# Will this change to a Trainium2 kernel pass its check?

The kernel runs 3 model parts in a row (amd135, samvit, qwen05) on the 8 cores of one Trainium2 chip. It is written with Tile and Bass and kept as a source tree under src/, which a build step joins into one file. The check builds it, runs it in the instruction-level simulator with the race detector on, and compares the outputs with a reference. The source before the change passes.

## The change

~~~diff
--- a/src/amd135/mlp.py
+++ b/src/amd135/mlp.py
@@ -54,7 +54,7 @@
             if 4 * r + j >= 2:
                 a.wait_ge(s.hid, 4 * r + j - 1)
             if j == 2:
-                a.wait_ge(s.rx, r + 1)
+                a.wait_ge(s.rx, 16 * r + 16)
             over = (t.stat[:, 1:2], t.rB[:])[j // 2]
             a.activation(t.sg[:, j % 2], t.bank(2 * (j % 2)), ACT.Silu, scale=over).then_inc(s.sg, 1)
         if j:
--- a/src/common/arena.py
+++ b/src/common/arena.py
@@ -55,8 +55,9 @@
     ("kn", [4, 1024], BF, "@kg"),
     ("kpos", [4, 8, P], BF, "@vg"),
     ("xq", [896], BF, "@kg+8192"),
-    ("pgh", [8, 14], BF, "@kg+10240"),
-    ("pgx", [8, 14], F32, "@kg+10496"),
+    ("pgh", [8, 14], BF, "@pT+6208"),
+    ("pgx", [8, 14], F32, "@vg+8192"),
+    ("pgt", [8, P], BF, "@kg+9984"),
     ("yq", [8, 112], F32, "@kt"),
     ("qx", [7, 2], F32, "@pT"),
     ("qa", [7, 2], F32, "@pT+64"),
@@ -79,6 +80,7 @@
     ("qo", [7, 2], BF, "@pT+2432"),
     ("ph", [7, 2], BF, "@pT+2496"),
     ("px", [7, 2], F32, "@pT+2560"),
+    ("pt", [P], BF, "@pT+5952"),
     ("sq", [80], BF, "@pT+2624"),
     ("hq", [80], BF, "@pT+2816"),
     ("yp", [112], F32, "@pT+3008"),
--- a/src/common/halves.py
+++ b/src/common/halves.py
@@ -6,7 +6,7 @@
     jobs = [(flat(t.hB), flat(t.hT), s.hx, 8)]
     if rms:
         k.pool.wait_ge(s.rs, 2 * i + 2)
-        jobs.append((t.rB[:], t.stat[:, 1:2], s.rx, 1))
+        jobs.append((t.rB[:], t.stat[:, 1:2], s.rx, 16))
     k.pool.wait_ge(s.ht, 4 * i + 4)
     sends.to_neighbour(k, jobs, s.lhx)
 def send_part(k, i):
--- a/src/common/sends.py
+++ b/src/common/sends.py
@@ -1,11 +1,10 @@
 from src.common.kinds import CORES
 from src.common.routes import NODE, rank, route
-ENGINES = 4
-def to_rank0(k, dst, src, arrived, left):
+def to_rank0(k, dst, src, arrived, left, engines):
     for arm in k.pool.switch_core_id(n=NODE):
-        k.pool.remote_dma(dst(rank(arm)), src, remote_sem=arrived, local_sem=left, **route(arm, 0, ENGINES))
+        k.pool.remote_dma(dst(rank(arm)), src, remote_sem=arrived, local_sem=left, **route(arm, 0, engines))
         if rank(arm):
-            k.pool.sem_inc(arrived, ENGINES * CORES)
+            k.pool.sem_inc(arrived, engines * CORES)
 def to_pair(k, dst, src, arrived, left):
     for arm in k.pool.switch_core_id(n=NODE):
         r = rank(arm)
--- a/src/qwen05/finish.py
+++ b/src/qwen05/finish.py
@@ -4,18 +4,18 @@
     k.pool.memset(k.t.yq[:], 0.0).then_inc(k.s.qg, 1)
 def emit(k):
     t, s, v = k.t, k.s, k.dve
-    v.wait_ge(s.y2a, 32)
+    v.wait_ge(s.y2a, 64)
     v.tensor_reduce(t.ys[:], t.yq[:].rearrange("p r n -> p n r"), X, ALU.add).then_inc(s.qd, 1)
-    v.wait_ge(s.qd, 26)
+    v.wait_ge(s.qd, 28)
     v.wait_ge(s.pgb, 16)
     x = t.pgx[:].rearrange("p r (c b) -> p c r b", b=2)
     y = t.ys[:].rearrange("p (c r b) -> p c r b", c=CHUNKS, b=2)
     v.tensor_tensor(t.yb[:].rearrange("p c (r b) -> p c r b", b=2), y, x, ALU.add).then_inc(s.qd, 1)
-    k.pe.wait_ge(s.qd, 27)
+    k.pe.wait_ge(s.qd, 29)
     for c in range(CHUNKS):
         last = k.pe.transpose(t.bank16(7)[0:16, 128 * c : 128 * c + 128], t.yb[:, c], t.eye[:, 0])
     last.then_inc(s.qp, 1)
-    v.wait_ge(s.qp, 13)
-    src = t.bank16(7)[0:16, 0:896].rearrange("t (c p) -> t c p", c=CHUNKS)
-    v.tensor_copy(t.yo[0:16, :].rearrange("t (p c) -> t c p", c=CHUNKS), src).then_inc(s.qd, 1)
+    v.wait_ge(s.qp, 15)
+    src = t.bank16(7)[0:16, 0:896].rearrange("t (c p) -> t p c", c=CHUNKS)
+    v.tensor_copy(t.yo[0:16, :].rearrange("t (p c) -> t p c", c=CHUNKS), src).then_inc(s.qd, 1)
 
--- a/src/qwen05/mlp.py
+++ b/src/qwen05/mlp.py
@@ -7,7 +7,7 @@
     t, s, pe = k.t, k.s, k.pe
     for n in (FIRST_LOAD + 4, FIRST_LOAD + 5):
         pe.wait_ge(s.ld[n % 10], 32 * (n // 10 + 1))
-    pe.wait_ge(s.pga, 16)
+    pe.wait_ge(s.qd, 25)
     for i, name in enumerate(("gate", "up")):
         for j, (h0, hn) in enumerate(BLOCKS):
             out = t.bank(4 + i)[0:hn, 16 * j : 16 * j + 16].rearrange("p (r b) -> p r b", b=2)
@@ -17,7 +17,7 @@
     last.then_inc(s.qp, 1)
 def gates(k):
     t, s = k.t, k.s
-    k.act.wait_ge(s.qp, 11)
+    k.act.wait_ge(s.qp, 13)
     for rows, cols in ((128, slice(0, 64)), (96, slice(64, 80))):
         last = k.act.activation(t.sq[0:rows, cols], t.bank(4)[0:rows, cols], ACT.Silu)
     last.then_inc(s.qa, 1)
@@ -27,7 +27,7 @@
     last.then_inc(s.qd, 1)
 def down(k):
     t, s, pe = k.t, k.s, k.pe
-    pe.wait_ge(s.qd, 24)
+    pe.wait_ge(s.qd, 26)
     for m in range(CHUNKS):
         out = t.bank(6)[:, 16 * m : 16 * m + 16]
         for j, (_, hn) in enumerate(BLOCKS):
@@ -35,8 +35,8 @@
             lhsT = k.t.ring[0:hn, n % 10, first + m : first + m + 890 : 7]
             last = pe.matmul(out, lhsT, t.hq[0:hn, 16 * j : 16 * j + 16], start=j == 0, stop=j == 4)
     last.then_inc(s.qp, 1)
-    k.dve.wait_ge(s.qp, 12)
+    k.dve.wait_ge(s.qp, 14)
     k.dve.tensor_copy(t.yp[:], t.bank(6)[:, 0:112]).then_inc(s.qd, 1)
-    k.pool.wait_ge(s.qd, 25)
-    sends.to_rank0(k, lambda r: t.yq[:, r], t.yp[:], s.y2a, s.ly2)
+    k.pool.wait_ge(s.qd, 27)
+    sends.to_rank0(k, lambda r: t.yq[:, r], t.yp[:], s.y2a, s.ly2, 8)
 
--- a/src/qwen05/out.py
+++ b/src/qwen05/out.py
@@ -16,7 +16,18 @@
     k.dve.tensor_tensor(t.px[:], t.qx[:], out, ALU.add).then_inc(s.qd, 1)
 def gather(k):
     t, s = k.t, k.s
-    k.pool.wait_ge(s.qd, 23)
-    exchange.gather(k, t.pgh[:], t.ph[:].rearrange("p c b -> p (c b)"), s.pga, s.lpg)
-    exchange.gather(k, t.pgx[:], t.px[:].rearrange("p c b -> p (c b)"), s.pgb, s.lpg)
+    flat = lambda ap: ap[:].rearrange("p c b -> p (c b)")
+    k.pe.wait_ge(s.qd, 23)
+    k.pe.transpose(t.bank16(1)[0:14, 0:128], flat(t.ph), t.eye[:, 0]).then_inc(s.qp, 1)
+    k.dve.wait_ge(s.qp, 11)
+    k.dve.tensor_copy(t.pt[0:14], t.bank16(1)[0:14, 0:128]).then_inc(s.qd, 1)
+    k.pool.wait_ge(s.qd, 24)
+    exchange.gather(k, t.pgt[0:14], t.pt[0:14], s.pga, s.lpg)
+    exchange.gather(k, t.pgx[:], flat(t.px), s.pgb, s.lpg)
+    k.pe.wait_ge(s.pga, 16)
+    for r in range(8):
+        last = k.pe.transpose(t.bank16(3)[:, 14 * r : 14 * r + 14], t.pgt[0:14, r], t.eye[0:14, 0, 0:14])
+    last.then_inc(s.qp, 1)
+    k.dve.wait_ge(s.qp, 12)
+    k.dve.tensor_copy(t.pgh[:].rearrange("p r n -> p (r n)"), t.bank16(3)[:, 0:112]).then_inc(s.qd, 1)
 
--- a/src/samvit/finish.py
+++ b/src/samvit/finish.py
@@ -8,5 +8,5 @@
     t, s = k.t, k.s
     k.pool.wait_ge(s.x, X0 + 2)
     sends.deal(k, t.xq[0:4], t.xb[:], s.hq, s.lhq)
-    sends.to_rank0(k, lambda r: k.y1_all[:, r], t.xb[:], s.y1a, s.ly1)
+    sends.to_rank0(k, lambda r: k.y1_all[:, r], t.xb[:], s.y1a, s.ly1, 4)
 
--- a/src/samvit/swap.py
+++ b/src/samvit/swap.py
@@ -9,5 +9,5 @@
 def send_input(k):
     t, s = k.t, k.s
     k.pool.wait_ge(s.xa, 16)
-    sends.to_rank0(k, lambda r: k.y0_all[:, r], t.xs[:], s.y0a, s.ly0)
+    sends.to_rank0(k, lambda r: k.y0_all[:, r], t.xs[:], s.y0a, s.ly0, 4)
 
--- a/src/schedule.py
+++ b/src/schedule.py
@@ -25,7 +25,7 @@
 xs brow hank turn mnew tabT vrow gains hank32 cs2 tq tabB kn hB rB pr po"""
 SAMVIT = "ring eye vecs brow hank x xb hT kT vA qT mE mT pT rs4 mix mixT hid hidT stat lnst xs kp vp kn kpos xq hB pr po"
 QWEN05 = """ring eye vecs turn ones ones32 mnew stat kpos xq pgh pgx yq qx qa qs qm qh qk qc qg qn vt ma mb mc nm d28 qw qwn rq qo
-ph px sq hq yp ys yb yo"""
+ph px pt pgt sq hq yp ys yb yo"""
 def first_meeting(k):
     t, nc = k.t, k.nc
     nc.gpsimd.memset(t.knock[:], 0.0)
@@ -126,7 +126,7 @@
         halves.residual(k, sam_config.ROUND, k.t.xb[:])
         sam_finish.hand_over(k)
         k.sp.wait_ge(s.y0a, 32)
-        for sem, n in ((s.lpk, 16), (s.lpv, 16), (s.ly0, 4), (s.ly1, 4), (s.lhx, 26), (s.lpx, 48)):
+        for sem, n in ((s.lpk, 16), (s.lpv, 16), (s.ly0, 4), (s.ly1, 4), (s.lhx, 56), (s.lpx, 48)):
             k.pool.wait_ge(sem, n)
         k.close((s.dn, 6), (s.po, 3), (s.x, 7))
 def qwen05(k):
@@ -150,12 +150,12 @@
         q_mlp.gates(k)
         q_mlp.down(k)
         q_finish.emit(k)
-        for sem, n in ((s.lpg, 32), (s.ly2, 4)):
+        for sem, n in ((s.lpg, 32), (s.ly2, 8)):
             k.pool.wait_ge(sem, n)
         for arm in k.pool.switch_core_id(n=128):
             if arm.logical % 8 == 0:
                 k.pool.wait_ge(s.lhq, 16)
-        k.close((s.qp, 13), (s.qa, 3), (s.qd, 28))
+        k.close((s.qp, 15), (s.qa, 3), (s.qd, 30))
 def run(k):
     nc = k.nc
     k.y1_all = nc.dram_tensor("y1_all", [P, CORES, 768], BF)
~~~

## Review

The diff moves pgh and pgx, adds pt and pgt, changes DMA engine counts and rx thresholds, and shifts qp and qd counts. This look asks where the arena places each tile and which tiles share bytes with the moved ones.

~~~text
$ cat -n src/common/arena.py | sed -n '1,80p'
1	from concourse import mybir
2	from src.common.kinds import BF, F32, P
3	BYTES = {BF: 2, F32: 4}
4	RING, SLOT = 10, 6144
5	ROWS = [
6	    ("ring", [RING, SLOT], BF, None),
7	    ("kg", [8, 768], BF, None),
8	    ("vg", [8, 780], BF, None),
9	    ("kt", [6, 1024], BF, None),
10	    ("eye", [3, P], BF, None),
11	    ("mask", [8, 64], BF, None),
12	    ("maskw", [2, P], BF, None),
13	    ("vecs", [96], F32, None),
14	    ("brow", [768], BF, None),
15	    ("cs", [4, 32], F32, None),
16	    ("csr", [4, 32], F32, None),
17	    ("hank", [2, 6, 256], BF, None),
18	    ("turn", [5, P], BF, None),
19	    ("ones", [P], BF, None),
20	    ("ones32", [P], F32, None),
21	    ("mnew", [14], BF, None),
22	    ("tabT", [640], F32, None),
23	    ("vrow", [P], BF, None),
24	    ("gains", [76], BF, None),
25	    ("x", [768], F32, None),
26	    ("xb", [768], BF, None),
27	    ("hT", [6, P], BF, None),
28	    ("ra", [768], BF, None),
29	    ("rb", [768], BF, None),
30	    ("kr", [768], BF, None),
31	    ("qr", [768], BF, None),
32	    ("kT", [6, P], BF, None),
33	    ("vA", [12, 65], BF, None),
34	    ("qT", [6, P], BF, None),
35	    ("mE", [3, 66], BF, None),
36	    ("mL", [6], BF, None),
37	    ("mT", [3, P], BF, None),
38	    ("pT", [4, 2, 512], BF, None),
39	    ("rs4", [3, 4], F32, None),
40	    ("mix", [768], BF, None),
41	    ("mixT", [6, P], BF, None),
42	    ("sg", [2, 512], BF, "@pT"),
43	    ("hid", [2, 768], BF, "@pT+4096"),
44	    ("hidT", [24, P], BF, None),
45	    ("stat", [16], F32, None),
46	    ("lnst", [16], F32, None),
47	    ("hank32", [6, 352], BF, "@hidT"),
48	    ("hB", [6, P], BF, "@kr"),
49	    ("rB", [1], F32, None),
50	    ("pr", [768], F32, "@mix"),
51	    ("po", [768], F32, "@ra"),
52	    ("xs", [768], BF, "@qr"),
53	    ("kp", [2, 768], BF, "@kt"),
54	    ("vp", [2, 780], BF, "@kt+3072"),
55	    ("kn", [4, 1024], BF, "@kg"),
56	    ("kpos", [4, 8, P], BF, "@vg"),
57	    ("xq", [896], BF, "@kg+8192"),
58	    ("pgh", [8, 14], BF, "@kg+10240"),
59	    ("pgx", [8, 14], F32, "@kg+10496"),
60	    ("yq", [8, 112], F32, "@kt"),
61	    ("qx", [7, 2], F32, "@pT"),
62	    ("qa", [7, 2], F32, "@pT+64"),
63	    ("qs", [7, 2], F32, "@pT+128"),
64	    ("qm", [8], F32, "@pT+192"),
65	    ("qh", [7, 2], BF, "@pT+256"),
66	    ("qk", [9, 2], BF, "@pT+320"),
67	    ("qc", [30], F32, "@pT+384"),
68	    ("qg", [14, 2], BF, "@pT+512"),
69	    ("qn", [2], BF, "@pT+576"),
70	    ("vt", [P], BF, "@pT+640"),
71	    ("ma", [28], F32, "@pT+896"),
72	    ("mb", [28], F32, "@pT+1024"),
73	    ("mc", [28], BF, "@pT+1152"),
74	    ("nm", [1], F32, "@pT+1216"),
75	    ("d28", [28], BF, "@pT+1280"),
76	    ("qw", [2, 224], BF, "@pT+1344"),
77	    ("qwn", [2, 14], BF, "@pT+2240"),
78	    ("rq", [28], F32, "@pT+2304"),
79	    ("qo", [7, 2], BF, "@pT+2432"),
80	    ("ph", [7, 2], BF, "@pT+2496"),
~~~

This look asks how the remaining arena entries and the placement code resolve an anchor such as @pT+6208 and what checks overlap.

~~~text
$ cat -n src/common/arena.py | sed -n '81,160p'
81	    ("px", [7, 2], F32, "@pT+2560"),
82	    ("sq", [80], BF, "@pT+2624"),
83	    ("hq", [80], BF, "@pT+2816"),
84	    ("yp", [112], F32, "@pT+3008"),
85	    ("ys", [112], F32, "@pT+3456"),
86	    ("yb", [7, 16], BF, "@pT+3904"),
87	    ("yo", [896], BF, "@pT+4160"),
88	    ("tabA", [384], F32, "@hidT"),
89	    ("tabB", [512], F32, "@mix"),
90	    ("tq", [1], F32, "@mix+2048"),
91	    ("cs2", [2, 32], BF, None),
92	    ("knock", [16], BF, None),
93	    ("knocks", [8, 16], BF, None),
94	]
95	BANKS = 8
96	class Arena:
97	    def __init__(self, nc):
98	        size, at = {}, {}
99	        top = 0
100	        for name, shape, kind, place in ROWS:
101	            n = BYTES[kind]
102	            for d in shape:
103	                n *= d
104	            size[name] = n
105	            if place is None:
106	                at[name] = top
107	                top += -(-n // 64) * 64
108	            else:
109	                host, _, more = place[1:].partition("+")
110	                at[name] = at[host] + int(more or 0)
111	        base = -(-nc.sbuf_base // 64) * 64
112	        self.slab = nc.alloc_sbuf_tensor("arena", [P, top + base - nc.sbuf_base], mybir.dt.uint8)
113	        self.names = [row[0] for row in ROWS]
114	        for name, shape, kind, _ in ROWS:
115	            setattr(self, name, nc.alloc_sbuf_tensor_at(name, [P, *shape], kind, offset=base + at[name]))
116	        self.pairs = [nc.alloc_psum_tensor(f"pair{i}", [P, 1024], F32) for i in range(BANKS // 2)]
117	    def bank(self, i):
118	        return self.pairs[i // 2][:, 512 * (i % 2) : 512 * (i % 2) + 512]
119	    def bank16(self, i):
120	        return self.bank(i).bitcast(BF)
121	    def pair(self, i):
122	        return self.pairs[i]
~~~

The arena gives fixed offsets without an overlap check: yo ends at pT+5952, xq at kg+9984 and kpos at vg+8192. Hazards: shared bytes, PSUM banks 1 and 3, rx and y2a counts, PE order. The diff changes waits on lhx and ly2. This look asks which rounds the phases run and what the closing waits are in the second half of the schedule.

~~~text
$ cat -n src/schedule.py | sed -n '81,160p'
81	                consts.spread_bias(k)
82	            attend.emit(k, r)
83	            weight = lambda c, r=r: stream.row(k, *plan.narrow(r, plan.WO + c), 768)
84	            out.product(k, r, 0, weight)
85	            out.turn(k, r, 1)
86	            out.turned(k, r, 1)
87	            out.product(k, r, 1, weight)
88	            out.residual(k, r)
89	            if r == 1:
90	                gather.release(k)
91	            norm.rms(k, 2 * r + 1, 2 * r + 1, consts.gain(k, 12 + 6 * r), EPS)
92	            halves.swap_rows(k, r, True)
93	            if r == 1:
94	                consts.build_later(k)
95	            mlp.emit(k, r)
96	            halves.send_part(k, r)
97	            halves.residual(k, r, k.t.xb[:] if r == LAYERS - 1 else k.t.x[:])
98	        finish.hand_over(k, 2 * LAYERS)
99	        for sem, n in ((s.lk, 48 * LAYERS), (s.lv, 16 * LAYERS), (s.crl, 16)):
100	            k.pool.wait_ge(sem, n)
101	        k.pool.wait_ge(s.lxa, 16)
102	        k.close((s.dn, 4), (s.po, 2), (s.x, 4))
103	def samvit(k):
104	    s = k.s
105	    tensors = k.used(SAMVIT) + [k.y0_all[:, :, :], k.y1_all[:, :, :]]
106	    with k.tc.tile_critical(done=k.ended(tensors, (s.ep, s.ea, s.ev, s.eg, s.es))):
107	        feed_more(k)
108	        norm.layer(k, sam_config.NORM, 0, (s.xa, 16), k.t.xs, sam_config.G_A, sam_config.B_A, sam_config.EPS)
109	        sam_finish.begin(k)
110	        sam_qkv.products(k)
111	        sam_qkv.leave(k)
112	        swap.keys_and_values(k)
113	        swap.send_input(k)
114	        cache.turn(k)
115	        sam_attend.emit(k)
116	        weight = lambda i: stream.row(k, *sam_plan.narrow(sam_plan.WO + i), 768)
117	        out.product(k, sam_config.ROUND, 0, weight, (sam_qkv.bias(k, sam_config.B_O), k.t.brow))
118	        out.turn(k, sam_config.ROUND, 1)
119	        out.turned(k, sam_config.ROUND, 1)
120	        out.product(k, sam_config.ROUND, 1, weight)
121	        out.residual(k, sam_config.ROUND)
122	        norm.layer(k, sam_config.NORM + 1, 1, (s.x, sam_config.X0 + 1), k.t.x, sam_config.G_M, sam_config.B_M, sam_config.EPS)
123	        halves.swap_rows(k, sam_config.ROUND, False)
124	        sam_mlp.emit(k)
125	        halves.send_part(k, sam_config.ROUND)
126	        halves.residual(k, sam_config.ROUND, k.t.xb[:])
127	        sam_finish.hand_over(k)
128	        k.sp.wait_ge(s.y0a, 32)
129	        for sem, n in ((s.lpk, 16), (s.lpv, 16), (s.ly0, 4), (s.ly1, 4), (s.lhx, 26), (s.lpx, 48)):
130	            k.pool.wait_ge(sem, n)
131	        k.close((s.dn, 6), (s.po, 3), (s.x, 7))
132	def qwen05(k):
133	    t, s = k.t, k.s
134	    tensors = k.used(QWEN05)
135	    with k.tc.tile_critical(done=k.ended(tensors, (s.ep, s.ea, s.ev, s.eg, s.es))):
136	        begin.emit(k)
137	        q_norm.emit(k, t.qx[:], q_config.G_A, t.qh[:], 1, 1, 0)
138	        q_finish.clear(k)
139	        q_qkv.products(k)
140	        q_qkv.turns(k)
141	        q_scores.products(k)
142	        q_scores.maxima(k)
143	        q_scores.weights(k)
144	        q_mix.products(k)
145	        q_mix.leave(k)
146	        q_out.product(k)
147	        q_norm.emit(k, t.px[:], q_config.G_M, t.ph[:], 9, 19, 3)
148	        q_out.gather(k)
149	        q_mlp.products(k)
150	        q_mlp.gates(k)
151	        q_mlp.down(k)
152	        q_finish.emit(k)
153	        for sem, n in ((s.lpg, 32), (s.ly2, 4)):
154	            k.pool.wait_ge(sem, n)
155	        for arm in k.pool.switch_core_id(n=128):
156	            if arm.logical % 8 == 0:
157	                k.pool.wait_ge(s.lhq, 16)
158	        k.close((s.qp, 13), (s.qa, 3), (s.qd, 28))
159	def run(k):
160	    nc = k.nc
~~~

The diff passes 8 and 4 engines into route. This look asks how route builds the transfer arguments and which engine counts it accepts.

~~~text
$ cat -n src/common/routes.py | sed -n '1,70p'
1	from concourse.libnrt import get_dma_mask_from_physical, logical_to_physical_core_id
2	from src.common.kinds import CORES
3	NODE = 128
4	def rank(arm):
5	    return arm.logical % CORES
6	def route(arm, target, engines, skip=0):
7	    base = arm.logical - rank(arm)
8	    here = logical_to_physical_core_id(arm.logical, arm.node_id_4, trn_type="TRN2")
9	    there = logical_to_physical_core_id(base + target, arm.node_id_4, trn_type="TRN2")
10	    free = get_dma_mask_from_physical(here, there)
11	    bits = [e for e in range(16) if free >> e & 1][skip : skip + engines]
12	    assert len(bits) == engines and here // CORES == there // CORES
13	    return dict(pid=there % CORES, routing_id=arm.pa.rid, dma_engine_mask=sum(1 << e for e in bits))
~~~

route asserts that enough engines are free for the pair of cores, and the to_rank0 call for yq now asks for 8. Still open are the engine counts: routes.py gives each engine of a route one bit in a mask. This look asks what halves.py orders before and after the exchange of hT and the scale.

~~~text
$ cat -n src/common/halves.py | sed -n '1,50p'
1	from src.common import sends
2	from src.common.kinds import ALU
3	def swap_rows(k, i, rms):
4	    t, s = k.t, k.s
5	    flat = lambda ap: ap[:].rearrange("p c n -> p (c n)")
6	    jobs = [(flat(t.hB), flat(t.hT), s.hx, 8)]
7	    if rms:
8	        k.pool.wait_ge(s.rs, 2 * i + 2)
9	        jobs.append((t.rB[:], t.stat[:, 1:2], s.rx, 1))
10	    k.pool.wait_ge(s.ht, 4 * i + 4)
11	    sends.to_neighbour(k, jobs, s.lhx)
12	def send_part(k, i):
13	    t, s = k.t, k.s
14	    k.act.wait_ge(s.dn, 2 * i + 1)
15	    k.act.copy(t.po[:], t.pair(2)[:, 0:768]).then_inc(s.po, 1)
16	    k.pool.wait_ge(s.po, i + 1)
17	    sends.to_neighbour(k, [(t.pr[:], t.po[:], s.px, 16)], s.lpx)
18	def residual(k, i, out):
19	    t, s, v = k.t, k.s, k.dve
20	    v.wait_ge(s.px, 16 * i + 16)
21	    v.tensor_tensor(t.x[:], t.x[:], t.pr[:], ALU.add).then_inc(s.xr, 1)
22	    v.wait_ge(s.dn, 2 * i + 2)
23	    v.wait_ge(s.xr, i + 1)
24	    v.tensor_tensor(out, t.x[:], t.pair(0)[:, 0:768], ALU.add).then_inc(s.x, 1)
~~~

Counts of qp and qd shift in the diff. This look asks for increments and waits on qp, qd and qa in src.

~~~text
$ grep -rnE 's\.(qp|qd|qa)\b' src
src/qwen05/mix.py:9:    pe.wait_ge(s.qa, 2)
src/qwen05/mix.py:26:    last.then_inc(s.qp, 1)
src/qwen05/mix.py:29:    v.wait_ge(s.qp, 8)
src/qwen05/mix.py:30:    v.reciprocal(t.rq[0:64], t.bank(0)[0:64, 0:28]).then_inc(s.qd, 1)
src/qwen05/mix.py:31:    v.wait_ge(s.qd, 17)
src/qwen05/mix.py:37:    last.then_inc(s.qd, 1)
src/qwen05/norm.py:6:    v.wait_ge(s.qd, dve)
src/qwen05/norm.py:7:    v.tensor_tensor(t.qs[:], x, x, ALU.mult).then_inc(s.qd, 1)
src/qwen05/norm.py:8:    v.tensor_tensor(t.qa[:], x, g, ALU.mult).then_inc(s.qd, 1)
src/qwen05/norm.py:9:    k.pe.wait_ge(s.qd, dve + 1)
src/qwen05/norm.py:11:    k.pe.matmul(sums, t.ones32[:], t.qs[:].rearrange("p c b -> p (c b)"), start=True, stop=True).then_inc(s.qp, 1)
src/qwen05/norm.py:12:    v.wait_ge(s.qp, pe + 1)
src/qwen05/norm.py:13:    v.tensor_reduce(t.qm[:, 0:2], sums.rearrange("p (c b) -> p b c", b=2), X, ALU.add).then_inc(s.qd, 1)
src/qwen05/norm.py:14:    k.pool.wait_ge(s.qd, dve + 3)
src/qwen05/norm.py:20:    v.tensor_tensor(out, t.qa[:], r, ALU.mult).then_inc(s.qd, 1)
src/qwen05/mlp.py:17:    last.then_inc(s.qp, 1)
src/qwen05/mlp.py:20:    k.act.wait_ge(s.qp, 11)
src/qwen05/mlp.py:23:    last.then_inc(s.qa, 1)
src/qwen05/mlp.py:24:    k.dve.wait_ge(s.qa, 3)
src/qwen05/mlp.py:27:    last.then_inc(s.qd, 1)
src/qwen05/mlp.py:30:    pe.wait_ge(s.qd, 24)
src/qwen05/mlp.py:37:    last.then_inc(s.qp, 1)
src/qwen05/mlp.py:38:    k.dve.wait_ge(s.qp, 12)
src/qwen05/mlp.py:39:    k.dve.tensor_copy(t.yp[:], t.bank(6)[:, 0:112]).then_inc(s.qd, 1)
src/qwen05/mlp.py:40:    k.pool.wait_ge(s.qd, 25)
src/qwen05/finish.py:8:    v.tensor_reduce(t.ys[:], t.yq[:].rearrange("p r n -> p n r"), X, ALU.add).then_inc(s.qd, 1)
src/qwen05/finish.py:9:    v.wait_ge(s.qd, 26)
src/qwen05/finish.py:13:    v.tensor_tensor(t.yb[:].rearrange("p c (r b) -> p c r b", b=2), y, x, ALU.add).then_inc(s.qd, 1)
src/qwen05/finish.py:14:    k.pe.wait_ge(s.qd, 27)
src/qwen05/finish.py:17:    last.then_inc(s.qp, 1)
src/qwen05/finish.py:18:    v.wait_ge(s.qp, 13)
src/qwen05/finish.py:20:    v.tensor_copy(t.yo[0:16, :].rearrange("t (p c) -> t c p", c=CHUNKS), src).then_inc(s.qd, 1)
src/qwen05/begin.py:8:    last.then_inc(s.qp, 1)
src/qwen05/begin.py:9:    k.dve.wait_ge(s.qp, 1)
src/qwen05/begin.py:10:    k.dve.tensor_copy(t.qx[:], out).then_inc(s.qd, 1)
src/qwen05/scores.py:7:    pe.wait_ge(s.qd, 10)
src/qwen05/scores.py:21:    last.then_inc(s.qp, 1)
src/qwen05/scores.py:24:    v.wait_ge(s.qp, 5)
src/qwen05/scores.py:27:        v.tensor_reduce((t.ma, t.mb)[a][:].rearrange("p (k g) -> p k g", k=4), src, X, ALU.max).then_inc(s.qd, 1)
src/qwen05/scores.py:28:    v.wait_ge(s.qd, 12)
(71 lines in all)
~~~

The moved tiles and the to_rank0 signature need every user found. This look asks where exchange.gather, to_rank0, pgh, pgx, pga, pgb, y2a, lpg, ly2 and ENGINES appear in src.

~~~text
$ grep -rnE 'exchange|to_rank0|pgh|pgx|s\.pg[ab]|y2a|lpg|ly2|ENGINES' src
src/qwen05/mlp.py:10:    pe.wait_ge(s.pga, 16)
src/qwen05/mlp.py:16:                last = pe.matmul(out, row(k, n, first + h0, hn), t.pgh[:, :, 2 * c : 2 * c + 2], start=c == 0, stop=c == CHUNKS - 1)
src/qwen05/mlp.py:41:    sends.to_rank0(k, lambda r: t.yq[:, r], t.yp[:], s.y2a, s.ly2)
src/qwen05/finish.py:7:    v.wait_ge(s.y2a, 32)
src/qwen05/finish.py:10:    v.wait_ge(s.pgb, 16)
src/qwen05/finish.py:11:    x = t.pgx[:].rearrange("p r (c b) -> p c r b", b=2)
src/qwen05/out.py:1:from src.common import exchange
src/qwen05/out.py:20:    exchange.gather(k, t.pgh[:], t.ph[:].rearrange("p c b -> p (c b)"), s.pga, s.lpg)
src/qwen05/out.py:21:    exchange.gather(k, t.pgx[:], t.px[:].rearrange("p c b -> p (c b)"), s.pgb, s.lpg)
src/samvit/swap.py:12:    sends.to_rank0(k, lambda r: k.y0_all[:, r], t.xs[:], s.y0a, s.ly0)
src/samvit/finish.py:11:    sends.to_rank0(k, lambda r: k.y1_all[:, r], t.xb[:], s.y1a, s.ly1)
src/schedule.py:27:QWEN05 = """ring eye vecs turn ones ones32 mnew stat kpos xq pgh pgx yq qx qa qs qm qh qk qc qg qn vt ma mb mc nm d28 qw qwn rq qo
src/schedule.py:153:        for sem, n in ((s.lpg, 32), (s.ly2, 4)):
src/schedule.py:172:        k.sp.wait_ge(k.s.pga, 16)
src/common/sends.py:3:ENGINES = 4
src/common/sends.py:4:def to_rank0(k, dst, src, arrived, left):
src/common/sends.py:6:        k.pool.remote_dma(dst(rank(arm)), src, remote_sem=arrived, local_sem=left, **route(arm, 0, ENGINES))
src/common/sends.py:8:            k.pool.sem_inc(arrived, ENGINES * CORES)
src/common/arena.py:58:    ("pgh", [8, 14], BF, "@kg+10240"),
src/common/arena.py:59:    ("pgx", [8, 14], F32, "@kg+10496"),
src/common/signals.py:12:qp qa qd qg pga pgb lpg y2a ly2
src/amd135/finish.py:1:from src.common import exchange
src/amd135/finish.py:5:    exchange.wait_credits(k, s.crd, 1)
src/amd135/finish.py:6:    exchange.scatter_rows(k, t.xs[:], t.xb[:], s.xa, s.lxa)
src/amd135/gather.py:3:from src.common import exchange
src/amd135/gather.py:14:        exchange.gather(k, k.keys_all[r][g][:, :, :], piece, s.ka[r][g], s.lk)
src/amd135/gather.py:16:    exchange.gather_rows(k, k.values_all[r][:, :, :], t.vA[:].rearrange("p h e -> p (h e)"), (s.vr0, s.vr1)[r], s.lv)
src/amd135/gather.py:24:        sp.wait_ge(s.ka[r][g], exchange.SHARED)
src/amd135/gather.py:26:    sp.wait_ge((s.vr0, s.vr1)[r], exchange.SHARED)
src/amd135/gather.py:39:    exchange.give_credits(k, s.crd, s.crl)
~~~

The added transposes write banks 1 and 3. This look asks which lines use PSUM banks in the qwen05 part, to learn what else lies in banks 1 and 3.

~~~text
$ grep -rnE 'bank|pair\(' src/qwen05
src/qwen05/mix.py:12:    sums, mixes = t.bank(0)[0:64, 0:28], t.bank(7)[0:64, 0:28]
src/qwen05/mix.py:30:    v.reciprocal(t.rq[0:64], t.bank(0)[0:64, 0:28]).then_inc(s.qd, 1)
src/qwen05/mix.py:36:            last = v.tensor_tensor(out, t.bank(7)[0:64, src], t.rq[0:64, src], ALU.mult)
src/qwen05/norm.py:10:    sums = t.bank(1)[:, 0:14]
src/qwen05/mlp.py:13:            out = t.bank(4 + i)[0:hn, 16 * j : 16 * j + 16].rearrange("p (r b) -> p r b", b=2)
src/qwen05/mlp.py:22:        last = k.act.activation(t.sq[0:rows, cols], t.bank(4)[0:rows, cols], ACT.Silu)
src/qwen05/mlp.py:26:        last = k.dve.tensor_tensor(t.hq[0:rows, cols], t.bank(5)[0:rows, cols], t.sq[0:rows, cols], ALU.mult)
src/qwen05/mlp.py:32:        out = t.bank(6)[:, 16 * m : 16 * m + 16]
src/qwen05/mlp.py:39:    k.dve.tensor_copy(t.yp[:], t.bank(6)[:, 0:112]).then_inc(s.qd, 1)
src/qwen05/finish.py:16:        last = k.pe.transpose(t.bank16(7)[0:16, 128 * c : 128 * c + 128], t.yb[:, c], t.eye[:, 0])
src/qwen05/finish.py:19:    src = t.bank16(7)[0:16, 0:896].rearrange("t (c p) -> t c p", c=CHUNKS)
src/qwen05/begin.py:5:    out = t.bank(0)[:, 0:14].rearrange("p (c b) -> p c b", b=2)
src/qwen05/cache.py:12:        bank = t.bank16(6 + bk % 2)
src/qwen05/cache.py:14:            last = k.pe.transpose(bank[:, 128 * j : 128 * j + 128], t.kn[:, bk, 128 * j : 128 * j + 128], t.eye[:, 0])
src/qwen05/cache.py:22:        (eng.copy if bk % 2 == 0 else eng.tensor_copy)(out, t.bank16(6 + bk % 2)[:, :]).then_inc(sem, 1)
src/qwen05/scores.py:14:                add(pe, t.bank(4 + a)[:, c : c + 7], t.kpos[h, bk, jp], q, start=bk == 0 and jp == 0)
src/qwen05/scores.py:16:        out = t.bank(4 + kv)[0:2, N : N + 14]
src/qwen05/scores.py:20:        last = add(pe, t.bank(4 + kv)[0:2, N : N + 14], t.eye[rows, 1, 0:2], t.mnew[rows, :], stop=True)
src/qwen05/scores.py:26:        src = t.bank(4 + a)[:, 0:N].rearrange("p (k j g) -> p k g j", k=4, j=8)
src/qwen05/scores.py:33:        new = t.bank(4 + kv)[0:2, N : N + 14].rearrange("p (g b) -> p b g", b=2)
src/qwen05/scores.py:37:    pe.matmul(t.bank(6)[0:28, 0:128], t.mc[:], t.eye[:, 0], start=True, stop=True).then_inc(s.qp, 1)
src/qwen05/scores.py:39:    v.tensor_reduce(t.nm[0:28], t.bank(6)[0:28, 0:128], X, ALU.max, negate=True).then_inc(s.qd, 1)
src/qwen05/scores.py:45:        out = t.bank(4 + a)[:, 0:N].rearrange("p (k j g) -> p k j g", k=4, j=8)
src/qwen05/scores.py:48:        last = add(pe, t.bank(4 + a)[0:2, N : N + 14].rearrange("p (g b) -> p g b", b=2), t.ones[0:28, 0:2], own, stop=True)
src/qwen05/scores.py:52:    both = t.pair(2)[:].rearrange("p (a n) -> p a n", a=2)
src/qwen05/qkv.py:11:        out = t.bank(2)[:, 2 * m : 2 * m + 2]
src/qwen05/qkv.py:21:    v.tensor_tensor(t.qk[:], t.bank(2)[:, 0:18].rearrange("p (m b) -> p m b", b=2), bias, ALU.add).then_inc(s.qd, 1)
src/qwen05/qkv.py:23:    bank = t.bank(3)
src/qwen05/qkv.py:26:        pe.matmul(bank[:, 14 * i : 14 * i + 14], t.turn[:, which], q, start=True, stop=True)
src/qwen05/qkv.py:28:        pe.matmul(bank[:, 32 + 14 * i : 46 + 14 * i], t.turn[:, which], q, start=True, stop=True)
src/qwen05/qkv.py:29:    pe.matmul(bank[:, 28:30], t.eye[:, 0], t.qk[:, 7], start=True, stop=True)
src/qwen05/qkv.py:30:    pe.matmul(bank[:, 60:62], t.turn[:, TURNED], t.qk[:, 7], start=True, stop=True)
src/qwen05/qkv.py:31:    pe.matmul(bank[0:2, 64:192], t.qk[:, 8], t.eye[:, 0], start=True, stop=True).then_inc(s.qp, 1)
src/qwen05/qkv.py:33:    v.tensor_scalar(t.qc[:], bank[:, 0:30], t.vecs[:, COS : COS + 1], None, ALU.mult).then_inc(s.qd, 1)
src/qwen05/qkv.py:39:        turned = bank[:, 32 + 14 * i : 46 + 14 * i].rearrange("p (m b) -> p m b", b=2)
src/qwen05/qkv.py:42:    v.scalar_tensor_tensor(t.qn[:], bank[:, 60:62], sin, t.qc[:, 28:30], ALU.mult, ALU.add)
src/qwen05/qkv.py:43:    v.tensor_copy(t.vt[0:2, :], bank[0:2, 64:192]).then_inc(s.qd, 1)
src/qwen05/out.py:9:    out = t.bank(2)[:, 0:14].rearrange("p (m b) -> p m b", b=2)
~~~

Bank 1 holds the sums of norm.py and bank 3 the products of qkv.py lines 23 to 43. The first added transpose reads ph, a bf16 tile written by norm.py line 20; the eight into bank 3 read pgt. This look asks which qd and qp counts the second norm reaches.

~~~text
$ cat -n src/qwen05/norm.py | sed -n '1,30p'
1	from src.common.kinds import ALU, X
2	from src.qwen05.config import CHUNKS, EPS, WIDTH
3	def emit(k, x, gains, out, pe, dve, pool):
4	    t, s, v = k.t, k.s, k.dve
5	    g = t.vecs[:, gains : gains + CHUNKS].unsqueeze(2).broadcast_to([128, CHUNKS, 2])
6	    v.wait_ge(s.qd, dve)
7	    v.tensor_tensor(t.qs[:], x, x, ALU.mult).then_inc(s.qd, 1)
8	    v.tensor_tensor(t.qa[:], x, g, ALU.mult).then_inc(s.qd, 1)
9	    k.pe.wait_ge(s.qd, dve + 1)
10	    sums = t.bank(1)[:, 0:14]
11	    k.pe.matmul(sums, t.ones32[:], t.qs[:].rearrange("p c b -> p (c b)"), start=True, stop=True).then_inc(s.qp, 1)
12	    v.wait_ge(s.qp, pe + 1)
13	    v.tensor_reduce(t.qm[:, 0:2], sums.rearrange("p (c b) -> p b c", b=2), X, ALU.add).then_inc(s.qd, 1)
14	    k.pool.wait_ge(s.qd, dve + 3)
15	    k.pool.tensor_scalar(t.qm[:, 2:4], t.qm[:, 0:2], 1.0 / WIDTH, EPS, ALU.mult, ALU.add).then_inc(s.qg, 1)
16	    k.pool.wait_ge(s.qg, pool + 1)
17	    k.pool.tensor_tensor(t.qm[:, 4:6], t.qm[:, 2:4], t.stat[:, 15:16].broadcast_to([128, 2]), ALU.pow).then_inc(s.qg, 1)
18	    v.wait_ge(s.qg, pool + 2)
19	    r = t.qm[:, 4:6].unsqueeze(1).broadcast_to([128, CHUNKS, 2])
20	    v.tensor_tensor(out, t.qa[:], r, ALU.mult).then_inc(s.qd, 1)
~~~

The bank list showed bank 3 readers at qkv.py. This look asks whether they lie on DVE and before the count of 23.

~~~text
$ cat -n src/qwen05/qkv.py | sed -n '1,50p'
1	from src.common.kinds import ALU
2	from src.common.stream import row
3	from src.qwen05.config import B_QKV, CHUNKS, COS, FIRST_LOAD, HIGH, HIGH_TURNED, LOW, LOW_TURNED, SIN, TURNED
4	from src.qwen05.plan import at
5	def products(k):
6	    t, s, pe = k.t, k.s, k.pe
7	    for n in range(FIRST_LOAD, FIRST_LOAD + 4):
8	        pe.wait_ge(s.ld[n % 10], 32 * (n // 10 + 1))
9	    pe.wait_ge(s.qd, 5)
10	    for m in range(9):
11	        out = t.bank(2)[:, 2 * m : 2 * m + 2]
12	        for c in range(CHUNKS):
13	            n, first = at("q", c) if m < 7 else at("kv"[m - 7], c)
14	            lhsT = row(k, n, first + (128 * m if m < 7 else 0), 128)
15	            last = pe.matmul(out, lhsT, t.qh[:, c], start=c == 0, stop=c == CHUNKS - 1)
16	    last.then_inc(s.qp, 1)
17	def turns(k):
18	    t, s, v, pe = k.t, k.s, k.dve, k.pe
19	    bias = t.vecs[:, B_QKV : B_QKV + 9].unsqueeze(2).broadcast_to([128, 9, 2])
20	    v.wait_ge(s.qp, 3)
21	    v.tensor_tensor(t.qk[:], t.bank(2)[:, 0:18].rearrange("p (m b) -> p m b", b=2), bias, ALU.add).then_inc(s.qd, 1)
22	    pe.wait_ge(s.qd, 6)
23	    bank = t.bank(3)
24	    q = t.qk[:, 0:7].rearrange("p m b -> p (m b)")
25	    for i, which in enumerate((LOW, HIGH)):
26	        pe.matmul(bank[:, 14 * i : 14 * i + 14], t.turn[:, which], q, start=True, stop=True)
27	    for i, which in enumerate((LOW_TURNED, HIGH_TURNED)):
28	        pe.matmul(bank[:, 32 + 14 * i : 46 + 14 * i], t.turn[:, which], q, start=True, stop=True)
29	    pe.matmul(bank[:, 28:30], t.eye[:, 0], t.qk[:, 7], start=True, stop=True)
30	    pe.matmul(bank[:, 60:62], t.turn[:, TURNED], t.qk[:, 7], start=True, stop=True)
31	    pe.matmul(bank[0:2, 64:192], t.qk[:, 8], t.eye[:, 0], start=True, stop=True).then_inc(s.qp, 1)
32	    v.wait_ge(s.qp, 4)
33	    v.tensor_scalar(t.qc[:], bank[:, 0:30], t.vecs[:, COS : COS + 1], None, ALU.mult).then_inc(s.qd, 1)
34	    v.wait_ge(s.qd, 7)
35	    sin = t.vecs[:, SIN : SIN + 1]
36	    heads = lambda ap: ap.rearrange("p (t m b) -> p t m b", t=2, m=7)
37	    for i in range(2):
38	        out = t.qg[:].rearrange("p (m t) b -> p t m b", t=2)[:, i]
39	        turned = bank[:, 32 + 14 * i : 46 + 14 * i].rearrange("p (m b) -> p m b", b=2)
40	        straight = t.qc[:, 14 * i : 14 * i + 14].rearrange("p (m b) -> p m b", b=2)
41	        v.scalar_tensor_tensor(out, turned, sin, straight, ALU.mult, ALU.add).then_inc(s.qd, 1)
42	    v.scalar_tensor_tensor(t.qn[:], bank[:, 60:62], sin, t.qc[:, 28:30], ALU.mult, ALU.add)
43	    v.tensor_copy(t.vt[0:2, :], bank[0:2, 64:192]).then_inc(s.qd, 1)
~~~

Bank 3 is read by DVE at qkv.py lines 33 to 43, before the count of 23, and bank 1 at norm.py line 13. pgx moves to vg+8192 and pgt to kg+9984. This look asks which lines of src touch vg, kg, kn, kpos and xq, so that each reader and writer is known.

~~~text
$ grep -rnE 't\.(vg|kg|kn|kpos|xq|hid|yo)\b' src
src/qwen05/finish.py:20:    v.tensor_copy(t.yo[0:16, :].rearrange("t (p c) -> t c p", c=CHUNKS), src).then_inc(s.qd, 1)
src/qwen05/begin.py:7:        last = k.pe.matmul(out[:, c], t.xq[0:4, c : c + 890 : 7], t.eye[0:4, 0, 1:4:2], start=True, stop=True)
src/qwen05/cache.py:5:        k.sp.dma_start(t.kn[:, 2 * half : 2 * half + 2], past[:, 2 * half : 2 * half + 2]).then_inc(s.kn, 16)
src/qwen05/cache.py:14:            last = k.pe.transpose(bank[:, 128 * j : 128 * j + 128], t.kn[:, bk, 128 * j : 128 * j + 128], t.eye[:, 0])
src/qwen05/cache.py:19:        out = t.kpos[:, bk].rearrange("p j n -> p (j n)")
src/qwen05/scores.py:14:                add(pe, t.bank(4 + a)[:, c : c + 7], t.kpos[h, bk, jp], q, start=bk == 0 and jp == 0)
src/samvit/mlp.py:37:    flips(k.pe, t.bank16(6 + j % 2), t.hid[:, j % 2], 0, 6, t.eye[:, 0], 6).then_inc(s.th, 1)
src/samvit/mlp.py:56:        a.activation(t.hid[:, j % 2], t.pair(j % 2)[:, 0:768], ACT.Gelu_apprx_tanh).then_inc(s.hid, 1)
src/samvit/finish.py:10:    sends.deal(k, t.xq[0:4], t.xb[:], s.hq, s.lhq)
src/schedule.py:179:    nc.sync.dma_start(k.outs[2][:, :], k.t.yo[0:16, :])
src/amd135/mlp.py:37:    flips(k.pe, t.bank16(6 + j % 2), t.hid[:, j % 2], 0, 4, t.eye[:, 0], 4).then_inc(s.th, 1)
src/amd135/mlp.py:72:        v.scalar_tensor_tensor(t.hid[:, j % 2, 0:512], up_, over, t.sg[:, j % 2], ALU.mult, ALU.mult).then_inc(s.hid, 1)
src/amd135/columns.py:47:                last = add(pe, out, t.pT[:, m % 4, a, at : at + n], t.vg[:, 2 * w + u, v0 : v0 + 65], start=first, stop=end)
src/amd135/scores.py:10:    keys = t.kg[:].rearrange("p r (h i) -> p h r i", h=6)[:, hp, :, 0:64]
src/amd135/scores.py:19:    keys = t.kg[:].rearrange("p r (h i) -> p h r i", h=6)[:, hp, :, 64:128]
src/amd135/gather.py:25:        sp.dma_start(t.kg[:, :, 256 * g : 256 * g + 256], k.keys_all[r][g][:, :, :]).then_inc(s.kf[r][g], 16)
src/amd135/gather.py:27:    sp.dma_start(t.vg[:], k.values_all[r][:, :, :]).then_inc(s.vf, 16)
src/amd135/gather.py:30:    src = t.kg[:].rearrange("p r (h b i) -> p h b r i", h=PAIRS, b=8)
~~~

The transfer of pgx into vg must follow the last use of vg on the receiver. This look asks how gather.py fills kg and vg and when credits are given.

~~~text
$ cat -n src/amd135/gather.py | sed -n '1,45p'
1	from src.amd135.config import LAYERS, PAIRS
2	from src.amd135.qkv import PIECES
3	from src.common import exchange
4	from src.common.kinds import BF, P
5	def buffers(k):
6	    shared = lambda name, shape: k.nc.dram_tensor(name, shape, BF, addr_space="Shared")
7	    k.keys_all = [[shared(f"keys{r}{g}", [P, 8, 256]) for g in range(PIECES)] for r in range(LAYERS)]
8	    k.values_all = [shared(f"values{r}", [P, 8, 780]) for r in range(LAYERS)]
9	def keys_and_values(k, r):
10	    t, s = k.t, k.s
11	    for g in range(PIECES):
12	        k.pool.wait_ge(s.kt, 3 * r + g + 1)
13	        piece = t.kT[:, 2 * g : 2 * g + 2].rearrange("p c n -> p (c n)")
14	        exchange.gather(k, k.keys_all[r][g][:, :, :], piece, s.ka[r][g], s.lk)
15	    k.pool.wait_ge(s.va, r + 1)
16	    exchange.gather_rows(k, k.values_all[r][:, :, :], t.vA[:].rearrange("p h e -> p (h e)"), (s.vr0, s.vr1)[r], s.lv)
17	    in_order(k, r)
18	def fetch(k, r):
19	    t, s, sp = k.t, k.s, k.sp
20	    if r:
21	        sp.wait_ge(s.pvd, 12 * r)
22	        sp.wait_ge(s.kl, 6 * r)
23	    for g in range(PIECES):
24	        sp.wait_ge(s.ka[r][g], exchange.SHARED)
25	        sp.dma_start(t.kg[:, :, 256 * g : 256 * g + 256], k.keys_all[r][g][:, :, :]).then_inc(s.kf[r][g], 16)
26	    sp.wait_ge((s.vr0, s.vr1)[r], exchange.SHARED)
27	    sp.dma_start(t.vg[:], k.values_all[r][:, :, :]).then_inc(s.vf, 16)
28	def in_order(k, r):
29	    t, s = k.t, k.s
30	    src = t.kg[:].rearrange("p r (h b i) -> p h b r i", h=PAIRS, b=8)
31	    for hp in range(PAIRS):
32	        if hp % 2 == 0:
33	            k.pool.wait_ge(s.kf[r][hp // 2], 16)
34	        out = t.kt[:, hp].rearrange("p (b r i) -> p b r i", b=8, r=8)
35	        k.pool.tensor_copy(out, src[:, hp]).then_inc(s.kl, 1)
36	def release(k):
37	    s = k.s
38	    k.pool.wait_ge(s.pvd, 12 * LAYERS)
39	    exchange.give_credits(k, s.crd, s.crl)
~~~

gather.py lines 37 to 39 give credits after pvd reaches 24, and the list shows vg read in columns.py and kg in scores.py and gather.py. The question now is whether the check agrees with a pass, with the split of 14 partitions and the engine masks unread.

## Verdict

1. The change moves pgh and pgx, sends ph transposed through pt and pgt, and widens the rB and yq transfers.
2. Bytes: yo ends at pT+5952; pt ends at 6208, pgh at 6432. xq ends at kg+9984; pgt ends at 12032 of 12288. kpos ends at vg+8192, where pgx starts. The earlier kg and vg readers lie in amd135; release waits for pvd 24 and finish.py waits for credits before the hand-over.
3. Banks: norm.py line 13 reads bank 1 before ph, which raises qd to 23; qkv.py lines 33 to 43 read bank 3 before that. PE waits for 23.
4. Counts: pt 24, pgh 25, hq 26, yp 27, ys 28, yb 29, yo 30; qp 11 and 12 for the transposes, then 13, 14, 15. The waits match.
5. rx receives 16 a round, and the wait is 16r+16. lhx is 24+24+8=56. y2a is 8 engines times 8 cores=64, and other ranks add 64 themselves; ly2 is 8.
6. Order: PE, DVE and Pool each wait for earlier work; SP's pga wait keeps its threshold.
7. The largest risk is the broadcast of 14 partitions with 16 increments, and route's assertion on 8 free engines. The lines read did not decide either, so both stay open; likely both hold. The copy in finish.py maps the same elements.

Forecast: passes.

## The check

~~~text
tile_stack_amd135_samvit_qwen05.py: 43 modules, 1701 lines
Relative error of output 0 in the simulator: 5.983e-03
Relative error of output 1 in the simulator: 7.603e-03
Relative error of output 2 in the simulator: 8.278e-03
1 passed
~~~

## What the pass rests on

The check passed with relative errors of 5.983e-03, 7.603e-03 and 8.278e-03, so the split of 14 partitions and the 8 engines held. The question is whether the new pga wait of PE alone orders the remote rows of pgt before the eight transposes that read them.

In src/qwen05/out.py, the PE wait on pga for 16 guards the eight transposes that read pgt, whose rows arrive by remote broadcast from the cores. PE's previous wait there, qd 23, covers the local ph. Without the pga wait, PE likely goes from the transpose of ph straight to pgt before the rows arrive. The bytes from kg+9984 on were last written through kg in amd135, so the simulator likely refuses the read of pgt.

~~~diff
--- a/src/qwen05/out.py
+++ b/src/qwen05/out.py
@@ -24,7 +24,6 @@
     k.pool.wait_ge(s.qd, 24)
     exchange.gather(k, t.pgt[0:14], t.pt[0:14], s.pga, s.lpg)
     exchange.gather(k, t.pgx[:], flat(t.px), s.pgb, s.lpg)
-    k.pe.wait_ge(s.pga, 16)
     for r in range(8):
         last = k.pe.transpose(t.bank16(3)[:, 14 * r : 14 * r + 14], t.pgt[0:14, r], t.eye[0:14, 0, 0:14])
     last.then_inc(s.qp, 1)
~~~

Bad read: the build should pass, then a PE transpose in src/qwen05/out.py should read pgt before arrival, likely reported as uninitialized or potentially conflicting with kg; a RaceCondition on pgt is the less likely outcome.

~~~text
tile_stack_amd135_samvit_qwen05.py: 43 modules, 1700 lines
E   concourse.bass_interp.WorkerFailure: Worker process crashed during simulation: 1 (exit code 1), 2 (exit code 1), 3 (exit code 1), 4 (exit code 1), 5 (exit code 1), 6 (exit code 1), 7 (exit code 1), 8 (exit code 1)
E   Worker 1 raised RuntimeError: This instruction reads timed_kernel/pgt_148, but timed_kernel/kg_95, which shares some of its bytes, wrote some of them last. On the chip the read gets timed_kernel/kg_95's data there. This simulation keeps the two tensors in separate arrays, so it would get what timed_kernel/pgt_148's own array holds. (A tensor has an array of its own if a remote DMA names it and the run has two or more worker processes, if it is not an internal tile, and always under BASS_SIM_TILE_ARENA=0.) To read timed_kernel/pgt_148's data, move the write of timed_kernel/kg_95 after this read. To read timed_kernel/kg_95's data, read it through timed_kernel/kg_95. If the kernel does not use those bytes, read only the part that timed_kernel/pgt_148 wrote, or write them through timed_kernel/pgt_148 first.
E   caused by RuntimeError: in instruction I-6825: OpDebugInfo(OpDebugInfoData { op_name: None, tensorizer_id: None, filename: Some("tile_stack_amd135_samvit_qwen05.py"), lineno: Some(1143), bass_funcname: Some("qwen05_out__gather"), kernel_name: Some("test_tile_stack_amd135_samvit_qwen05:timed_kernel"), 
E   (The other workers' errors are in this exception's `raised`, and on stderr.)
1 failed
~~~

## Why

In the changed src/qwen05/out.py, PE waits for pga to reach 16 before its eight transposes read pgt, whose rows arrive by exchange.gather. DVE then copies the result into pgh, and the gate and up matmuls in src/qwen05/mlp.py wait for qd 25. The changed kernel passed. With PE's pga wait alone removed, all eight workers crashed, and worker 1 reported a read of pgt where kg had written some of the bytes last. That message comes from the check on the last writer, not from the race detector. The runs do not isolate the new placements, the 16 engines for rB, the 8 engines for yq or the renumbered qp and qd waits. To carry away: in both passing versions PE's first read of the gathered ph rows stood behind pga 16, and the version without that wait failed.

Read before the verdict: src/common/arena.py:1-80, src/common/arena.py:81-160, src/schedule.py:81-160, src/common/routes.py:1-70, src/common/halves.py:1-50, src/qwen05/norm.py:1-30, src/qwen05/qkv.py:1-50, src/amd135/gather.py:1-45.
